# Will this change to a Trainium2 kernel pass its check?

The kernel runs 3 model parts in a row (vith, minicpm2, bitnet) on the 8 cores of one Trainium2 chip. It is written with Tile and Bass and kept as a source tree under src/, which a build step joins into one file. The check builds it, runs it in the instruction-level simulator with the race detector on, and compares the outputs with a reference. The source before the change passes.

## The change

~~~diff
--- a/src/bitnet/ffn.py
+++ b/src/bitnet/ffn.py
@@ -7,29 +7,34 @@
 from src.common.matmul import accumulate
 def tiles():
     return [(f * c.FF_P, min(c.FF_P, FF_OWN - f * c.FF_P)) for f in range(c.FF_TILES)]
-def parts():
-    return [(c.FF_P, slice(0, c.FF_TILES - 1)), (FF_LAST, slice(c.FF_TILES - 1, c.FF_TILES))]
-def product(k, w):
-    nc, h, acc = k.nc, k.buf("b_h2T"), k.bank("mm", (c.FF_P, c.FF_TILES, c.T))
-    for f, (at, n) in enumerate(tiles()):
-        accumulate(nc, acc[:n, f, :], [(k.buf(w)[:, m, at : at + n], h[:, m, :]) for m in range(c.TILES)])
+HALVES = (range(0, 2), range(2, c.FF_TILES))
+def product(k, w, half):
+    nc, h, acc = k.nc, k.buf("b_h2T"), k.bank("mm", (c.FF_P, len(half), c.T))
+    for i, f in enumerate(half):
+        at, n = tiles()[f]
+        accumulate(nc, acc[:n, i, :], [(k.buf(w)[:, m, at : at + n], h[:, m, :]) for m in range(c.TILES)])
     return acc
-def up(k):
-    nc, hid = k.nc, k.buf("b_hid")
-    a, b = (k.scratch((c.FF_P, c.FF_TILES, c.T), F32, "row32", 3) for _ in range(2))
-    gate = product(k, "b_wg")
-    out_proj.spread_rms(k)
-    factor = [(n, f, k.buf("b_rms")[:n, :].unsqueeze(1).broadcast_to([n, f.stop - f.start, c.T])) for n, f in parts()]
-    for n, f, r in factor:
-        nc.vector.scalar_tensor_tensor(a[:n, f, :], gate[:n, f, :], 0.0, r, ALU.max, ALU.mult)
-        nc.scalar.square(a[:n, f, :], a[:n, f, :])
-        nc.vector.tensor_mul(a[:n, f, :], a[:n, f, :], r)
-    rise = product(k, "b_wu")
-    for n, f, r in factor:
-        nc.vector.tensor_mul(hid[:n, f, :], a[:n, f, :], rise[:n, f, :])
-def send(k):
+def parts(half):
+    if half is HALVES[0]:
+        return [(c.FF_P, slice(0, 2), slice(0, 2))]
+    return [(n, slice(i, i + 1), slice(f, f + 1)) for i, (f, n) in enumerate(((2, c.FF_P), (3, FF_LAST)))]
+def up(k, half):
+    nc, hid, n_tiles = k.nc, k.buf("b_hid"), len(half)
+    a = k.scratch((c.FF_P, n_tiles, c.T), F32, "row32", 3)
+    gate = product(k, "b_wg", half)
+    if half is HALVES[0]:
+        out_proj.spread_rms(k)
+    factor = [(n, i, f, k.buf("b_rms")[:n, :].unsqueeze(1).broadcast_to([n, i.stop - i.start, c.T])) for n, i, f in parts(half)]
+    for n, i, f, r in factor:
+        nc.vector.scalar_tensor_tensor(a[:n, i, :], gate[:n, i, :], 0.0, r, ALU.max, ALU.mult)
+        nc.scalar.square(a[:n, i, :], a[:n, i, :])
+        nc.vector.tensor_mul(a[:n, i, :], a[:n, i, :], r)
+    rise = product(k, "b_wu", half)
+    for n, i, f, r in factor:
+        nc.vector.tensor_mul(hid[:n, f, :], a[:n, i, :], rise[:n, i, :])
+def send(k, half):
     moves, every = [], box(k, "A0", CORES, c.FF_TILES, c.T)
-    for n, f in parts():
+    for n, i, f in parts(half):
         flat = lambda t: t.rearrange("p f t -> p (f t)")
         out = every[:n, :, f, :].rearrange("p r f t -> p r (f t)")
         moves.append(gather(out, flat(k.buf("b_hid")[:n, f, :]), "R p f -> S p R f"))
--- a/src/common/down.py
+++ b/src/common/down.py
@@ -1,6 +1,5 @@
-from src.common.dims import BF16, CORES, P
+from src.common.dims import BANK_F32, BF16, CORES, P
 from src.common.matmul import accumulate, accumulate_last, fold
-PAIR = 2
 def plan(arena, cfg, g, first, last):
     arena.buf(f"{cfg.name}_hid{g.name}", (cfg.FF_P, cfg.FF_TILES - 1, g.tokens), BF16, first, last)
     arena.buf(f"{cfg.name}_last{g.name}", (cfg.FF_P, g.tokens), BF16, first, last)
@@ -9,13 +8,15 @@
     return k.buf(f"{cfg.name}_last{g.name}")[:] if last else k.buf(f"{cfg.name}_hid{g.name}")[:, f, :]
 def partial(k, name, moving, w, buffers, part):
     nc, (rows, tokens), n = k.nc, moving[0].shape, part.shape[2]
-    for a in range(0, n, PAIR):
-        bank, acc = k.banks.whole("mm", (P, PAIR, tokens))
-        out = part[:, :, a : a + PAIR, :].rearrange("p s m t -> p m s t")
+    step = BANK_F32 // tokens
+    for a in range(0, n, step):
+        tiles = min(step, n - a)
+        bank, acc = k.banks.whole("mm", (P, tiles, tokens))
+        out = part[:, :, a : a + tiles, :].rearrange("p s m t -> p m s t")
         moved = acc.rearrange("p m (s t) -> p m s t", s=CORES)
         def fill():
             groups = []
-            for m in range(PAIR):
+            for m in range(tiles):
                 cols = slice((a + m) * P, (a + m + 1) * P)
                 groups.append((acc[:, m, :], [(w[:rows, i, cols], x) for i, x in enumerate(moving)]))
             if not a:
@@ -23,12 +24,12 @@
             return [accumulate(nc, *g) for g in groups][-1]
         def move(on_dve):
             return nc.vector.tensor_copy(out, moved) if on_dve else nc.scalar.copy(out, moved)
-        k.pipeline.step(name, (bank, *buffers, part), fill, move)
+        k.pipeline.step(name, (bank, *buffers), fill, move)
         yield
 def project(k, cfg, g, w, w_tile, part):
     moving = [hidden(k, cfg, g, f) for f in range(cfg.FF_TILES)]
     buffers = [k.buf(f"{cfg.name}_{n}{g.name}") for n in ("hid", "last")]
-    yield from partial(k, "down", moving, w, (*buffers, w_tile), part)
+    yield from partial(k, "down", moving, w, (*buffers, w_tile, part), part[:])
 def folded(k, recv):
     tiles, mine = recv.shape[2], recv.shape[3]
     acc = k.bank("ac", (P, tiles, mine))
--- a/src/minicpm2/out_proj.py
+++ b/src/minicpm2/out_proj.py
@@ -4,21 +4,18 @@
 from src.common.residual import add_scaled
 from src.minicpm2.config import C as c
 from src.minicpm2.config import MIX_P, MIX_TILES
-def turn(k, g):
-    mix, out = k.buf(f"m_mix{g.name}"), k.buf(f"m_mixT{g.name}")
-    ps = k.bank("tr", (MIX_P, MIX_TILES, g.tokens), BF16)
-    for t in range(g.chunks):
-        for i in range(MIX_TILES):
-            k.nc.tensor.transpose(ps[:, i, t * P : (t + 1) * P], mix[:, t, i * MIX_P : (i + 1) * MIX_P], k.buf("ident")[:])
-    for i in range(MIX_TILES):
-        by_owner = out[:, i, :].rearrange("p (r t j) -> p t r j", r=CORES, j=OWN)
-        k.copy(by_owner, ps[:, i, :].rearrange("p (t r j) -> p t r j", r=CORES, j=OWN))
-def project(k, g):
-    turn(k, g)
+def project(k, g, t):
+    n = MIX_TILES
+    mix, mixT, w, part = (k.buf(x) for x in (f"m_mix{g.name}", f"m_mixT{t % 2}", "m_wo", "m_sum"))
+    ps = k.bank("tr", (MIX_P, n, P), BF16)
+    for i in range(n):
+        k.nc.tensor.transpose(ps[:, i, :], mix[:, t - g.first, i * MIX_P : (i + 1) * MIX_P], k.buf("ident")[:])
+    k.copy(mixT[:], ps)
     yield
-    mixT, w, part = k.buf(f"m_mixT{g.name}"), k.buf("m_wo"), k.buf("m_sum")
-    yield from down.partial(k, "out", [mixT[:, i, :] for i in range(MIX_TILES)], w, (mixT, w), part)
-    scatter_tiles(k, box(k, f"{g.name}1", CORES, c.TILES, g.mine), part[:])
+    rows = slice((t - g.first) * OWN, (t - g.first + 1) * OWN)
+    yield from down.partial(k, "out", [mixT[:, i, :] for i in range(n)], w, (mixT, w, part), part[:, :, :, rows])
+    if t == g.range[-1]:
+        scatter_tiles(k, box(k, f"{g.name}1", CORES, c.TILES, g.mine), part[:])
 def finish(k, g):
     acc = down.folded(k, box(k, f"{g.name}1", CORES, c.TILES, g.mine))
     add_scaled(k, k.buf(f"m_x1{g.name}")[:], acc, c.Y_SCALE, k.buf(f"m_x{g.name}")[:])
--- a/src/minicpm2/plan.py
+++ b/src/minicpm2/plan.py
@@ -23,7 +23,9 @@
     a.buf("m_sign", (P, 3), F32, "start", "v_attn")
     a.buf("m_wqkv", (P, c.TILES, Q + 2 * K), BF16, "v_qkv", "m_qkvB")
     a.buf("m_wo", (MIX_P, MIX_TILES, c.D), BF16, "v_qkv", "m_ffnA2")
-    a.buf("m_sum", (P, CORES, c.TILES, GROUPS[0].mine), BF16, "m_qkvB", "m_ffnA2")
+    for i in range(2):
+        a.buf(f"m_mixT{i}", (MIX_P, MIX_TILES, P), BF16, "m_qkvA", "m_ffnA2")
+    a.buf("m_sum", (P, CORES, c.TILES, GROUPS[0].mine), BF16, "m_qkvA", "m_ffnA2")
     a.buf("m_wgu", (P, 2, c.TILES, c.FF_TILES * c.FF_P), BF16, "v_out", "b_attn")
     a.buf("m_wdown", (c.FF_P, c.FF_TILES, c.D), BF16, "v_ffnA", "b_out")
     a.buf("m_qA", (P, c.T), BF16, "m_qkvA", "m_qkvB")
@@ -36,7 +38,6 @@
         a.buf(f"m_x{g.name}", (P, c.TILES, n), BF16, arrive, "b_out")
         a.buf(f"m_h{g.name}", (P, c.TILES, n), BF16, arrive, attn)
         a.buf(f"m_mix{g.name}", (P, g.chunks, c.COLS), BF16, attn, out)
-        a.buf(f"m_mixT{g.name}", (MIX_P, MIX_TILES, g.tokens), BF16, out, out)
         a.buf(f"m_x1{g.name}", (P, c.TILES, n), F32, out, leave)
         a.buf(f"m_h2{g.name}", (P, c.TILES, n), BF16, out, ffn)
         down.plan(a, c, g, *{"A": ("m_ffnA", "m_ffnA"), "B": ("m_ffnB2", "b_out")}[g.name])
--- a/src/schedule.py
+++ b/src/schedule.py
@@ -78,7 +78,7 @@
 WINDOWS = [
     900, *[430] * 7,
     *[350] * 3, *[300] * 4,
-    *[400] * 3, *[280] * 4, *[250] * 7,
+    *[400] * 3, *[280] * 4, *[350] * 5,
     800, *[500] * 3, 900, 900, *[500] * 4, 0,
 ]
 def load_later(k, stream):
@@ -86,16 +86,20 @@
     hidden, values, down = (lambda f=f: f(k, stream) for f in (m_plan.load_hidden, b_cache.load_values, b_plan.load_down))
     first, b = (hidden, issue(m_plan.DOWN_LOADS)), b_plan.LOADS
     stream.later(WINDOWS, *first, issue(b[:3]), values, issue(b[3:4]), issue(b[4:5]), issue(b[5:]), down)
+def warm(k, n):
+    for _ in range(n):
+        keep_warm(k, 1)
+        yield
 def vith_middle(k, stream):
     b_cache.load_keys(k, stream)
     stream.issue(m_plan.LOADS + m_plan.OUT_LOADS)
     load_later(k, stream)
-    run(weave(v_attention.run(k), *spread(v_ffn.fold_bias(k), 1)))
+    run(weave(v_attention.run(k), *spread(warm(k, 4), 1, times=4)))
     stream.window()
+    run(v_ffn.fold_bias(k))
     run(v_out_proj.project(k, A))
     run(weave(v_out_proj.normalize(k, A), *spread(v_out_proj.project(k, B), 1)))
-    warm = (call(keep_warm, k, 1) for _ in range(6))
-    run(weave(v_out_proj.normalize(k, B), *spread(chain(*warm), 1, times=3, count=2)))
+    run(weave(v_out_proj.normalize(k, B), *spread(warm(k, 8), 1, times=3, count=3)))
 def vith_to_minicpm2(k, stream):
     scale = m_qkv.scale_weights(k)
     run(weave(v_ffn.run(k, A), *spread(stream.windows(7), 2, times=7), *spread(scale, 1, times=6, count=2)))
@@ -105,34 +109,34 @@
     v_handover.finish(k, B)
     second = m_norm_in.run(k, B)
     run(limit(second, 1))
-    loads = stream.windows(4)
-    run(weave(m_attention.run(k, A), (1, second, 1), (2, second, 0), *spread(loads, 4, times=4)))
+    first = m_out_proj.project(k, A, 0)
+    script = [(1, second, 1), (2, second, 0), *spread(stream.windows(4), 4, times=4), *spread(first, 5, times=4)]
+    run(weave(m_attention.run(k, A), *spread(warm(k, 3), 2, times=3), *script))
 def minicpm2(k, stream):
-    run(m_out_proj.project(k, A))
-    run(weave(m_qkv.heads(k, B), *spread(stream.windows(3), 2, times=3)))
+    run(m_out_proj.project(k, A, 1))
+    run(weave(m_qkv.heads(k, B), *spread(stream.windows(3), 4, times=3)))
+    k.keys = b_cache.turn_keys(k)
+    run(limit(k.keys, 5))
     norms, ffn = m_out_proj.normalize(k, A), m_ffn.run(k, A)
     m_out_proj.finish(k, A)
     run(limit(norms, 1))
     script = [(1, norms, 1), (2, norms, 0), *spread(ffn, 3, times=6), *spread(stream.windows(4), 5, times=4)]
     run(weave(m_attention.run(k, B), *script))
-    loads, scale = stream.windows(7), b_qkv.scale_weights(k)
-    run(weave(ffn, *spread(loads, 1, times=6), *spread(scale, 1, times=7, count=3)))
-    run(loads, scale)
+    loads, scale = stream.windows(5), b_qkv.scale_weights(k)
+    run(weave(ffn, *spread(loads, 1, times=5), *spread(scale, 1, times=7, count=3)))
     m_ffn.send(k, A)
-    run(m_out_proj.project(k, B))
+    run(*(m_out_proj.project(k, B, t) for t in B.range), limit(k.keys, 6))
 def minicpm2_to_bitnet(k, stream):
     run(b_norm_in.run(k))
-    keys = b_cache.turn_keys(k)
     run(m_handover.turn_rows(k, A))
     b_norm_in.send_rows(k)
     m_out_proj.finish(k, B)
-    run(weave(m_out_proj.normalize(k, B), *spread(keys, 1, times=2, count=4)), keys)
-    run(stream.windows(1))
+    run(weave(m_out_proj.normalize(k, B), *spread(k.keys, 1, times=2, count=2)), stream.windows(1))
     b_norm_in.in_order(k)
     b_qkv.run(k)
     b_qkv.send(k)
     ffn = m_ffn.run(k, B)
-    run(weave(limit(ffn, 3), *spread(stream.windows(3), 1, times=3)))
+    run(weave(limit(ffn, 4), *spread(stream.windows(3), 2, times=3)))
     rows = chain(*(v_handover.turn_rows(k, g) for g in (A, B)))
     b_attention.turn_heads(k)
     gpsimd_behind(k, k.buf("b_cols")[:, 0, :])
@@ -140,20 +144,20 @@
     run(weave(b_attention.attend(k), *spread(stream.windows(2), 1, times=2)))
     b_attention.send(k)
     m_handover.store(k, A)
-    run(weave(limit(ffn, 5), *spread(stream.windows(4), 1, times=4)))
+    run(weave(limit(ffn, 3), *spread(stream.windows(4), 1, times=4)), rows)
+    v_handover.send_rows(k)
     b_out_proj.project(k)
     b_out_proj.send(k)
-    run(rows)
-    v_handover.send_rows(k)
+    v_handover.store(k)
     run(ffn)
     m_ffn.send(k, B)
-    v_handover.store(k)
 def bitnet(k, stream):
     b_out_proj.turn(k)
     run(stream.windows(1))
     b_out_proj.inverse_rms(k)
-    b_ffn.up(k)
-    b_ffn.send(k)
+    for half in b_ffn.HALVES:
+        b_ffn.up(k, half)
+        b_ffn.send(k, half)
     m_handover.finish(k, B)
     run(m_handover.turn_rows(k, B))
     m_handover.send_rows(k, B)
~~~

## Review

Which files under src are there, so that the arena, the banks, the pipeline, the boxes and the schedule can be located?

~~~text
$ wc -l src/*
    1 src/NAME
   89 src/bitnet/attention.py
   21 src/bitnet/cache.py
   13 src/bitnet/config.py
   46 src/bitnet/ffn.py
   31 src/bitnet/norm_in.py
   41 src/bitnet/out_proj.py
   51 src/bitnet/plan.py
   29 src/bitnet/qkv.py
   22 src/bitnet/rope.py
  206 src/build.py
   68 src/common/arena.py
   31 src/common/banks.py
   20 src/common/consts.py
   14 src/common/dims.py
   36 src/common/down.py
   73 src/common/exchange.py
   28 src/common/groups.py
   19 src/common/kernel.py
   19 src/common/layer.py
   24 src/common/matmul.py
   57 src/common/norms.py
    3 src/common/order.py
   10 src/common/output.py
   14 src/common/pipeline.py
   21 src/common/residual.py
   26 src/common/root.py
   63 src/common/softmax.py
   84 src/common/stream.py
   20 src/common/transpose.py
   32 src/common/vectors.py
   29 src/common/weave.py
   30 src/main.py
   17 src/minicpm2/attention.py
    6 src/minicpm2/config.py
   33 src/minicpm2/ffn.py
   13 src/minicpm2/handover.py
    9 src/minicpm2/norm_in.py
   29 src/minicpm2/out_proj.py
   48 src/minicpm2/plan.py
   41 src/minicpm2/qkv.py
   40 src/minicpm2/rope.py
  163 src/schedule.py
   23 src/vith/attention.py
    2 src/vith/config.py
   34 src/vith/ffn.py
   18 src/vith/handover.py
   60 src/vith/norm_in.py
   15 src/vith/out_proj.py
   60 src/vith/plan.py
   28 src/vith/qkv.py
 1910 total
~~~

The list showed 51 files, with src/common/arena.py, src/common/banks.py and src/common/exchange.py as the places for memory and transfers. How does the arena place buffers and judge their lifetimes?

~~~text
$ cat -n src/common/arena.py | sed -n '1,68p'
1	import random
2	from dataclasses import dataclass
3	from src.common.dims import P, size
4	LIMIT = 184 * 1024
5	GRAIN = 64
6	ORDERS = 600
7	@dataclass
8	class Buffer:
9	    name: str
10	    shape: tuple
11	    dtype: object
12	    first: int
13	    last: int
14	    over: str = ""
15	    offset: int = -1
16	    held: int = -1
17	    @property
18	    def bytes(self):
19	        n = size(self.dtype)
20	        for d in self.shape[1:]:
21	            n *= d
22	        return -(-n // GRAIN) * GRAIN
23	    def meets(self, other):
24	        return self.first <= max(other.last, other.held) and other.first <= max(self.last, self.held)
25	def fit(order):
26	    done, offsets = [], {}
27	    for b in order:
28	        at = 0
29	        for o in sorted((o for o in done if o.meets(b)), key=lambda o: offsets[o.name]):
30	            if offsets[o.name] - at >= b.bytes:
31	                break
32	            at = max(at, offsets[o.name] + o.bytes)
33	        offsets[b.name] = at
34	        done.append(b)
35	    return offsets
36	class Arena:
37	    def __init__(self, stages):
38	        self.at = {s: i for i, s in enumerate(stages)}
39	        self.buffers, self.tiles, self.pool = {}, {}, None
40	    def buf(self, name, shape, dtype, first, last, over=""):
41	        assert name not in self.buffers and shape[0] <= P, name
42	        b = self.buffers[name] = Buffer(name, tuple(shape), dtype, self.at[first], self.at[last], over)
43	        if over:
44	            base = self.buffers[over]
45	            assert max(base.last, base.held) < b.first and b.bytes <= base.bytes, name
46	            base.held = b.last
47	    def solve(self):
48	        rng, best = random.Random(1), None
49	        for n in range(ORDERS):
50	            noise = {b.name: 1 + (0.6 * rng.random() if n else 0) for b in self.buffers.values()}
51	            order = sorted((b for b in self.buffers.values() if not b.over), key=lambda b: (-b.bytes * noise[b.name], b.first, b.name))
52	            offsets = fit(order)
53	            peak = max(offsets[b.name] + b.bytes for b in order)
54	            if best is None or peak < best[0]:
55	                best = (peak, offsets)
56	            if peak <= LIMIT:
57	                break
58	        self.peak = best[0]
59	        assert self.peak <= LIMIT, f"SBUF plan needs {self.peak} bytes"
60	        for b in self.buffers.values():
61	            b.offset = best[1][b.over or b.name]
62	    def open(self, pool):
63	        self.pool = pool
64	    def tile(self, name):
65	        if name not in self.tiles:
66	            b = self.buffers[name]
67	            self.tiles[name] = self.pool.tile(list(b.shape), b.dtype, name=name, tag=name, offset=b.offset)
68	        return self.tiles[name]
~~~

Nothing has yet shown how the stages follow each other. What is the order of the phases in the schedule before the change?

~~~text
$ cat -n src/schedule.py | sed -n '1,80p'
1	from src.bitnet import attention as b_attention
2	from src.bitnet import cache as b_cache
3	from src.bitnet import ffn as b_ffn
4	from src.bitnet import norm_in as b_norm_in
5	from src.bitnet import out_proj as b_out_proj
6	from src.bitnet import plan as b_plan
7	from src.bitnet import qkv as b_qkv
8	from src.bitnet import rope as b_rope
9	from src.common import consts, vectors
10	from src.common.exchange import Wire
11	from src.common.groups import A, B
12	from src.common.matmul import keep_warm
13	from src.common.order import gpsimd_behind
14	from src.common.pipeline import Pipeline
15	from src.common.stream import Stream
16	from src.common.weave import call, chain, limit, run, spread, weave
17	from src.minicpm2 import attention as m_attention
18	from src.minicpm2 import ffn as m_ffn
19	from src.minicpm2 import handover as m_handover
20	from src.minicpm2 import norm_in as m_norm_in
21	from src.minicpm2 import out_proj as m_out_proj
22	from src.minicpm2 import plan as m_plan
23	from src.minicpm2 import qkv as m_qkv
24	from src.minicpm2 import rope as m_rope
25	from src.minicpm2.config import C as M
26	from src.vith import attention as v_attention
27	from src.vith import ffn as v_ffn
28	from src.vith import handover as v_handover
29	from src.vith import norm_in as v_norm_in
30	from src.vith import out_proj as v_out_proj
31	from src.vith import plan as v_plan
32	from src.vith import qkv as v_qkv
33	from src.vith.config import C as V
34	PHASES = [
35	    "start", "v_qkv", "v_attn", "v_out", "v_ffnA", "v_ffnB",
36	    "m_qkvA", "m_qkvB", "m_ffnA", "m_ffnA2", "m_ffnB", "m_ffnB2", "b_qkv", "b_attn", "b_out", "b_ffn", "end",
37	]
38	DRAM = {"y0": (V.T, V.D), "y1": (M.T, M.D)}
39	SENDS = 25
40	def program(k, stack):
41	    stream, k.pipeline = Stream(k), Pipeline(k)
42	    vith_start(k, stream)
43	    k.wire = Wire(k, stack, SENDS, DRAM)
44	    vith_middle(k, stream)
45	    vith_to_minicpm2(k, stream)
46	    minicpm2(k, stream)
47	    minicpm2_to_bitnet(k, stream)
48	    bitnet(k, stream)
49	def vith_start(k, stream):
50	    pid = k.nc.gpsimd.partition_id()
51	    v_norm_in.load(k)
52	    v_norm_in.load_gains(k)
53	    stream.issue(v_plan.QKV_LOADS)
54	    v_norm_in.load_bias(k)
55	    vectors.load(k)
56	    m_rope.load(k)
57	    b_rope.load(k)
58	    b_out_proj.load_gain(k)
59	    stream.issue(v_plan.LOADS)
60	    v_plan.load_hidden(k, stream)
61	    consts.make(k)
62	    v_norm_in.load_own_rows(k, pid)
63	    stats = [v_norm_in.statistics(k, t) for t in A.range]
64	    for t, (low, r) in zip(A.range, stats):
65	        v_norm_in.apply(k, t, low, r)
66	    stats = [v_norm_in.statistics(k, t) for t in B.range[:1]]
67	    keep_warm(k, 12)
68	    v_norm_in.prepare(k)
69	    run(v_norm_in.turn(k, A, 1))
70	    stats += [v_norm_in.statistics(k, t) for t in B.range[1:]]
71	    for t, (low, r) in zip(B.range, stats):
72	        v_norm_in.apply(k, t, low, r)
73	    vectors.turn(k)
74	    v_qkv.prepare(k)
75	    run(weave(v_qkv.run(k, A), *spread(v_norm_in.turn(k, B, 0), 3, count=3)))
76	    small = chain(*(call(v_norm_in.turn_own_rows, k, g) for g in (A, B)), m_rope.make(k), call(b_rope.make, k))
77	    run(weave(v_qkv.run(k, B), *spread(small, 2)))
78	WINDOWS = [
79	    900, *[430] * 7,
80	    *[350] * 3, *[300] * 4,
~~~

Nothing has yet shown how transfers between cores are ordered. How do box, gather, send and the semaphores work?

~~~text
$ cat -n src/common/exchange.py | sed -n '1,73p'
1	from dataclasses import dataclass
2	from src.common.dims import BF16, F32, P, WORLD
3	BOXES = {
4	    "A0": (P, 3072),
5	    "A1": (P, 3840),
6	    "B0": (P, 3072),
7	    "B1": (P, 3072),
8	    "X": (P, 320),
9	}
10	SCALES = {"A": 0, "B": 32}
11	FLOATS = {"scales": (64, 256), "sums": (8, 96)}
12	def plan(arena, first, last):
13	    for name, (p, cols) in BOXES.items():
14	        arena.buf(f"box_{name}", (p, cols), BF16, first, last)
15	    for name, shape in FLOATS.items():
16	        arena.buf(f"box_{name}", shape, F32, first, last)
17	@dataclass
18	class Move:
19	    out: object
20	    src: object
21	    how: dict
22	def gather(out, src, pattern):
23	    return Move(out, src, dict(repeat=pattern))
24	def scatter(out, src, pattern):
25	    return Move(out, src, dict(rearrange=pattern))
26	class Wire:
27	    def __init__(self, k, stack, sends, dram):
28	        self.dram = {name: k.nc.dram_tensor(name, list(shape), BF16) for name, shape in dram.items()}
29	        boxes = [k.buf(f"box_{name}")[:] for name in (*BOXES, *FLOATS)]
30	        whole = [t[tuple(slice(None) for _ in t.shape)] for t in self.dram.values()]
31	        self.cc = stack.enter_context(k.tc.collective(replica_groups=WORLD, shared_outs=[*boxes, *whole], sems=sends))
32	        self.sems = list(self.cc.sems)
33	    def take(self):
34	        return self.sems.pop(0)
35	    def begin(self, *moves):
36	        return self._add((self.take(), 0, []), moves)
37	    def finish(self, begun, *moves):
38	        sem, total, outs = self._add(begun, moves)
39	        self.cc.wait_inc(sem, total, acquire=outs)
40	    def send(self, *moves):
41	        self.finish(self.begin(*moves))
42	    def _add(self, begun, moves):
43	        sem, total, outs = begun
44	        for m in moves:
45	            total += self.cc.remote_dma_broadcast_einops(m.out, m.src, remote_sem=sem, **m.how)
46	        return sem, total, [*outs, *(m.out for m in moves)]
47	    @property
48	    def sent(self):
49	        return self.cc.last_trigger
50	def box(k, name, *dims):
51	    n, letters = 1, "abcd"[: len(dims)]
52	    for d in dims:
53	        n *= d
54	    v = k.buf(f"box_{name}")[:, :n]
55	    if len(dims) == 1:
56	        return v
57	    sizes = dict(zip(letters[:-1], dims))
58	    return v.rearrange(f"p ({' '.join(letters)}) -> p {' '.join(letters)}", **sizes)
59	def tiles(out, src):
60	    flat = src.rearrange("p m t -> p (m t)")
61	    return gather(out.rearrange("p r m t -> p r (m t)"), flat, "R p f -> S p R f")
62	def scale_row(k, group, n):
63	    at = SCALES[group]
64	    return k.buf("box_scales")[at : at + 1, : n * 8].rearrange("p (r m) -> p r m", m=n)
65	def scales(k, group, row):
66	    return gather(scale_row(k, group, row.shape[1]), row, "R p n -> S p R n")
67	def sums(k, row):
68	    return gather(k.buf("box_sums")[:], row, "R p n -> S (R p) n")
69	def scatter_tiles(k, out, src):
70	    flat = lambda t: t.rearrange("p r m t -> p r (m t)")
71	    k.wire.send(scatter(flat(out), flat(src), "R p S f -> S p R f"))
72	def scatter_mix(k, out, src):
73	    k.wire.send(scatter(out, src, "R (S j) t n -> S (t j) R n"))
~~~

The exchange lines showed one semaphore popped per send from a list of SENDS = 25 (src/schedule.py line 39), and b_ffn.send now runs twice. The change also weaves more generators into the stages. How do weave, spread, limit and run advance a generator, and what happens with entries left over?

~~~text
$ cat -n src/common/weave.py | sed -n '1,29p'
1	def run(*stages):
2	    for s in stages:
3	        for _ in s:
4	            pass
5	def chain(*stages):
6	    for s in stages:
7	        yield from s
8	def call(f, *args):
9	    f(*args)
10	    yield
11	def limit(steps, n):
12	    for _ in range(n):
13	        if next(steps, "end") == "end":
14	            return
15	        yield
16	def weave(main, *script):
17	    at = {}
18	    for n, steps, count in script:
19	        at.setdefault(n, []).append((steps, count))
20	    n = 0
21	    for n, _ in enumerate(main, 1):
22	        for steps, count in at.pop(n, ()):
23	            yield from limit(steps, count or 10**6)
24	        yield
25	    for n in sorted(at):
26	        for steps, count in at[n]:
27	            yield from limit(steps, count or 10**6)
28	def spread(steps, first, every=1, times=100, count=1):
29	    return [(first + i * every, steps, count) for i in range(times)]
~~~

The change moves m_sum and m_mixT to other phases. Which buffers of MiniCPM stand in the plan, and for which phases?

~~~text
$ cat -n src/minicpm2/plan.py | sed -n '1,48p'
1	from src.common import down
2	from src.common.dims import BF16, CHUNKS, CORES, F32, P
3	from src.common.groups import GROUPS
4	from src.common.stream import Load
5	from src.minicpm2.config import C as c
6	from src.minicpm2.config import K, MIX_P, MIX_TILES, Q, TURNED
7	ALL = ("core_a", "core_b", "hbm")
8	SHARDS = {f"minicpm2_{n}": (None, ALL) for n in ("w_q", "w_k", "w_v", "w_gate", "w_up")}
9	SHARDS |= {f"minicpm2_{n}": (ALL, None) for n in ("w_o", "w_down")}
10	VECTORS = [("minicpm2_g_a", c.TILES, P), ("minicpm2_g_m", c.TILES, P)]
11	LOADS = [
12	    Load("m_wqkv", "minicpm2_w_q", cols=(0, Q)),
13	    Load("m_wqkv", "minicpm2_w_k", cols=(Q, Q + K)),
14	    Load("m_wqkv", "minicpm2_w_v", cols=(Q + K, Q + 2 * K)),
15	]
16	OUT_LOADS = [Load("m_wo", "minicpm2_w_o", p=MIX_P)]
17	DOWN_LOADS = [Load("m_wdown", "minicpm2_w_down", p=c.FF_P)]
18	PHASES = {"A": ("v_ffnB", "m_qkvA", "m_qkvB", "m_ffnA", "m_ffnB"), "B": ("m_qkvA", "m_qkvB", "m_ffnA2", "b_attn", "b_out")}
19	def plan(a):
20	    a.buf("m_cs_rows", (P, 2, CHUNKS, TURNED), BF16, "start", "v_attn")
21	    a.buf("m_cs", (P, 2, 2, c.T), BF16, "start", "m_qkvB")
22	    a.buf("m_perm", (P, P), BF16, "start", "m_qkvB")
23	    a.buf("m_sign", (P, 3), F32, "start", "v_attn")
24	    a.buf("m_wqkv", (P, c.TILES, Q + 2 * K), BF16, "v_qkv", "m_qkvB")
25	    a.buf("m_wo", (MIX_P, MIX_TILES, c.D), BF16, "v_qkv", "m_ffnA2")
26	    a.buf("m_sum", (P, CORES, c.TILES, GROUPS[0].mine), BF16, "m_qkvB", "m_ffnA2")
27	    a.buf("m_wgu", (P, 2, c.TILES, c.FF_TILES * c.FF_P), BF16, "v_out", "b_attn")
28	    a.buf("m_wdown", (c.FF_P, c.FF_TILES, c.D), BF16, "v_ffnA", "b_out")
29	    a.buf("m_qA", (P, c.T), BF16, "m_qkvA", "m_qkvB")
30	    a.buf("m_qB", (c.HD, c.T), BF16, "m_qkvA", "m_qkvB")
31	    a.buf("m_kk", (P, c.T), BF16, "m_qkvA", "m_qkvB")
32	    a.buf("m_v", (P, CHUNKS, c.HD), BF16, "m_qkvA", "m_qkvB")
33	    a.buf("m_part", (P, CORES, c.TILES, GROUPS[0].mine), BF16, "m_ffnA", "b_out")
34	    for g in GROUPS:
35	        n, (arrive, attn, out, ffn, leave) = g.mine, PHASES[g.name]
36	        a.buf(f"m_x{g.name}", (P, c.TILES, n), BF16, arrive, "b_out")
37	        a.buf(f"m_h{g.name}", (P, c.TILES, n), BF16, arrive, attn)
38	        a.buf(f"m_mix{g.name}", (P, g.chunks, c.COLS), BF16, attn, out)
39	        a.buf(f"m_mixT{g.name}", (MIX_P, MIX_TILES, g.tokens), BF16, out, out)
40	        a.buf(f"m_x1{g.name}", (P, c.TILES, n), F32, out, leave)
41	        a.buf(f"m_h2{g.name}", (P, c.TILES, n), BF16, out, ffn)
42	        down.plan(a, c, g, *{"A": ("m_ffnA", "m_ffnA"), "B": ("m_ffnB2", "b_out")}[g.name])
43	        a.buf(f"m_y{g.name}", (P, c.TILES, n), BF16, leave, "b_ffn")
44	        a.buf(f"m_rows{g.name}", (n, c.D + (1024 if g is GROUPS[0] else 0)), BF16, leave, "b_ffn")
45	def load_hidden(k, stream):
46	    tile = k.buf("m_wgu")
47	    copies = [(tile[:, i], k.ins[n].rearrange("(k p) n -> p k n", p=P)) for i, n in enumerate(("minicpm2_w_gate", "minicpm2_w_up"))]
48	    stream.fill(tile, copies)
~~~

Semaphore supply is open: one hazard is a semaphore list that runs dry when b_ffn.send is called twice. Which lines in src call send, begin or root.send?

~~~text
$ grep -rnE 'wire\.(begin|send|take|sent|cc)|root\.send|scatter_(tiles|mix)\(|output\.|send(_rows)?\(k|\.sent|last_trigger' src
src/minicpm2/handover.py:10:def send_rows(k, g):
src/minicpm2/handover.py:11:    output.send_rows(k, "y1", (g, k.buf(f"m_rows{g.name}")[:, : c.D]))
src/minicpm2/handover.py:13:    output.store_rows(k, k.outs[1], "y1", g, g)
src/minicpm2/norm_in.py:8:    begun = k.wire.begin(tiles(box(k, f"{g.name}0", CORES, n, g.mine), x))
src/minicpm2/ffn.py:30:def send(k, g):
src/minicpm2/ffn.py:31:    scatter_tiles(k, arrived(k, g), k.buf("m_part")[:])
src/minicpm2/out_proj.py:21:    scatter_tiles(k, box(k, f"{g.name}1", CORES, c.TILES, g.mine), part[:])
src/minicpm2/out_proj.py:28:    begun = k.wire.begin(tiles(box(k, f"{g.name}0", CORES, c.TILES, g.mine), h2))
src/schedule.py:121:    m_ffn.send(k, A)
src/schedule.py:127:    b_norm_in.send_rows(k)
src/schedule.py:133:    b_qkv.send(k)
src/schedule.py:139:    m_handover.send_rows(k, A)
src/schedule.py:141:    b_attention.send(k)
src/schedule.py:145:    b_out_proj.send(k)
src/schedule.py:147:    v_handover.send_rows(k)
src/schedule.py:149:    m_ffn.send(k, B)
src/schedule.py:156:    b_ffn.send(k)
src/schedule.py:159:    m_handover.send_rows(k, B)
src/common/output.py:3:def send_rows(k, name, *groups):
src/common/output.py:7:    root.send(k, [(place(t), rows[i * OWN : (i + 1) * OWN, :]) for g, rows in groups for i, t in enumerate(g.range)])
src/common/root.py:9:def send(k, moves, own=True):
src/common/root.py:10:    sem, cc = k.wire.take(), k.wire.cc
src/common/exchange.py:49:        return self.cc.last_trigger
src/common/exchange.py:69:def scatter_tiles(k, out, src):
src/common/exchange.py:71:    k.wire.send(scatter(flat(out), flat(src), "R p S f -> S p R f"))
src/common/exchange.py:72:def scatter_mix(k, out, src):
src/common/exchange.py:73:    k.wire.send(scatter(out, src, "R (S j) t n -> S (t j) R n"))
src/vith/handover.py:15:def send_rows(k):
src/vith/handover.py:16:    output.send_rows(k, "y0", *((g, k.buf(f"v_rows{g.name}")[:]) for g in GROUPS))
src/vith/handover.py:18:    output.store_rows(k, k.outs[0], "y0", GROUPS[0], GROUPS[-1])
src/vith/attention.py:19:            send(k, g)
src/vith/attention.py:21:def send(k, g):
src/vith/attention.py:23:    scatter_mix(k, out, k.buf(f"v_mix{g.name}")[:])
src/vith/ffn.py:34:    scatter_tiles(k, box(k, f"{g.name}1", CORES, c.TILES, g.mine), part[:])
src/vith/out_proj.py:12:    begun = k.wire.begin(tiles(box(k, f"{g.name}0", CORES, c.TILES, g.mine), h2))
src/bitnet/norm_in.py:15:    begun = k.wire.begin(tiles(box(k, "A0", CORES, n, OWN), h))
src/bitnet/norm_in.py:22:def send_rows(k):
src/bitnet/norm_in.py:25:    k.wire.send(scatter(box(k, "X", Q_OWN), rows, "R j (S n) -> S (R j) n"))
src/bitnet/attention.py:87:def send(k):
src/bitnet/attention.py:89:    k.wire.send(gather(box(k, "A0", CORES, COLS), flat, "R p f -> S p R f"))
(47 lines in all)
~~~

The earlier lines did not show the BitNet buffers. Which phases hold the targets of the keys, b_wqkv and the other BitNet tiles?

~~~text
$ cat -n src/bitnet/plan.py | sed -n '1,51p'
1	from src.bitnet.config import C as c
2	from src.bitnet.config import FF_LAST, FF_OWN, IN_TILES, KV, KV_OWN, PAIRS, PAST, Q_OWN, SEQ
3	from src.common.dims import BF16, CORES, F32, OWN, P
4	from src.common.stream import Load
5	ALL = ("core_a", "core_b", "hbm")
6	SHARDS = {f"bitnet_{n}": (None, ALL) for n in ("w_q", "w_k", "w_v", "w_o", "w_gate", "w_up", "w_down")}
7	SHARDS |= {f"bitnet_{n}": (ALL, None, None, None) for n in ("k_past", "v_past")}
8	SHARDS["bitnet_g_m"] = (ALL,)
9	VECTORS = [("bitnet_g_a", c.TILES, P)]
10	LOADS = [
11	    Load("b_wqkv", "bitnet_w_q", cols=(0, Q_OWN)),
12	    Load("b_wqkv", "bitnet_w_k", cols=(Q_OWN, Q_OWN + KV_OWN)),
13	    Load("b_wqkv", "bitnet_w_v", cols=(Q_OWN + KV_OWN, Q_OWN + 2 * KV_OWN)),
14	    Load("b_wo", "bitnet_w_o"),
15	    Load("b_wg", "bitnet_w_gate", "(p k) n -> p k n"),
16	    Load("b_wu", "bitnet_w_up", "(p k) n -> p k n"),
17	]
18	def plan(a):
19	    a.buf("b_kn", (P, PAIRS // 4, 4, c.HD), BF16, "v_qkv", "m_ffnB")
20	    a.buf("b_kT", (P, PAIRS, PAST), BF16, "m_ffnB", "b_attn")
21	    a.buf("b_vn", (PAST, PAIRS, c.HD), BF16, "m_qkvB", "b_attn")
22	    a.buf("b_wqkv", (P, c.TILES, Q_OWN + 2 * KV_OWN), BF16, "m_qkvA", "b_qkv")
23	    a.buf("b_wo", (P, c.TILES, Q_OWN), BF16, "m_ffnA", "b_out")
24	    a.buf("b_wg", (P, c.TILES, FF_OWN), BF16, "m_ffnB2", "b_ffn")
25	    a.buf("b_wu", (P, c.TILES, FF_OWN), BF16, "b_attn", "b_ffn")
26	    a.buf("b_wd", (c.FF_P, CORES, c.FF_TILES, Q_OWN), BF16, "b_attn", "end")
27	    a.buf("b_rope", (P, P), BF16, "start", "b_attn")
28	    a.buf("b_gm", (c.T, Q_OWN), BF16, "start", "b_out")
29	    a.buf("b_rms", (P, c.T), F32, "b_out", "b_ffn")
30	    a.buf("b_rms_diag", (c.T, c.T), F32, "b_out", "b_ffn")
31	    a.buf("b_cs_row", (2, P), BF16, "start", "v_attn")
32	    a.buf("b_cs", (P, 2), F32, "start", "v_attn")
33	    a.buf("b_h", (P, IN_TILES, OWN), BF16, "m_ffnB", "b_qkv")
34	    a.buf("b_hT", (P, IN_TILES, c.T), BF16, "m_ffnB", "b_qkv")
35	    a.buf("b_qkv", (c.T, Q_OWN + 2 * KV_OWN), BF16, "m_ffnB", "b_attn")
36	    a.buf("b_cols", (P, c.HEADS + 2 * KV, SEQ), BF16, "b_attn", "b_attn")
37	    a.buf("b_turned", (P, c.HEADS + KV, SEQ), BF16, "b_attn", "b_attn")
38	    a.buf("b_mix", (P, c.HEADS, SEQ), BF16, "b_attn", "b_out")
39	    a.buf("b_mixT", (P, c.HEADS, c.T), BF16, "b_out", "b_out")
40	    a.buf("b_x1", (c.T, Q_OWN), F32, "b_out", "end")
41	    a.buf("b_x1h", (c.T, Q_OWN), BF16, "b_out", "b_ffn")
42	    a.buf("b_ssq", (c.T, 1), F32, "b_out", "b_ffn")
43	    a.buf("b_h2T", (P, c.TILES, c.T), BF16, "b_out", "b_ffn")
44	    a.buf("b_hid", (c.FF_P, c.FF_TILES, c.T), BF16, "b_ffn", "end")
45	    a.buf("b_y2", (c.T, Q_OWN), BF16, "end", "end")
46	def load_down(k, stream):
47	    tile, full = k.buf("b_wd"), c.FF_P * (c.FF_TILES - 1)
48	    rows = k.ins["bitnet_w_down"].rearrange("(r l) n -> r l n", r=CORES)
49	    copies = [(tile[:, :, f, :], rows[:, f * c.FF_P : (f + 1) * c.FF_P, :].rearrange("r p n -> p r n")) for f in range(c.FF_TILES - 1)]
50	    copies.append((tile[:FF_LAST, :, c.FF_TILES - 1, :], rows[:, full:, :].rearrange("r p n -> p r n")))
51	    stream.fill(tile, copies)
~~~

The key turning now starts in m_qkvB and is limited to 5 + 6 + 4 = 15 steps. How many steps does turn_keys yield, and which buffers and banks does it use?

~~~text
$ cat -n src/bitnet/cache.py | sed -n '1,21p'
1	from src.bitnet.config import PAIRS, PAST
2	from src.common.dims import BF16, P
3	RUN = 4
4	PART = PAST // RUN
5	def load_keys(k, stream):
6	    tile = k.buf("b_kn")
7	    src = k.ins["bitnet_k_past"].rearrange("b h s e -> (b h s) e").rearrange("(g p i) e -> p g i e", p=P, i=RUN)
8	    stream.fill(tile, [(tile[:], src)])
9	def load_values(k, stream):
10	    tile = k.buf("b_vn")
11	    src = k.ins["bitnet_v_past"].rearrange("b h (c i) e -> i c (b h) e", i=RUN)
12	    stream.fill(tile, [(tile[i * PART : (i + 1) * PART, :, :], src[i]) for i in range(RUN)])
13	def turn_keys(k):
14	    kn, kT = k.buf("b_kn"), k.buf("b_kT")
15	    for g in range(PAIRS // RUN):
16	        ps = k.bank("sc", (P, RUN, P), BF16)
17	        for i in range(RUN):
18	            k.nc.tensor.transpose(ps[:, i, :], kn[:, g, i, :], k.buf("ident")[:])
19	        out = kT[:, g * RUN : (g + 1) * RUN, :].rearrange("e a (i c) -> e i a c", i=RUN)
20	        k.copy(out, ps.rearrange("e i (a c) -> e i a c", a=RUN))
21	        yield
~~~

The plan places b_kT from m_ffnB only, while turn_keys now writes it before. The number of turn_keys steps is PAIRS // 4. What are PAIRS and PAST in src/bitnet/config.py?

~~~text
$ grep -rnE . src/bitnet/config.py
1:from src.common.dims import CORES
2:from src.common.layer import Layer
3:C = Layer("bitnet", T=96, D=2560, HEADS=20, HD=128, FF_P=128, FF_TILES=4, EPS=1e-6, SCALE=0.088388348)
4:IN_TILES = 12
5:KV = 5
6:GROUP = C.HEADS // KV
7:SEQ = C.T // CORES
8:PAST = 128
9:PAIRS = SEQ * KV
10:Q_OWN, KV_OWN = C.D // CORES, KV * C.HD // CORES
11:FF_OWN = 3456 // CORES
12:FF_LAST = FF_OWN - 3 * C.FF_P
13:SENDERS = C.T // 16
~~~

PAIRS = 12 times 5 = 60 gives 15 key steps, equal to 5 + 6 + 4. It is also open how Tile treats a tile placed by offset over an older tile. Which lines in the library handle the offset of a pool tile and its overlap or release?

~~~text
$ grep -rnE 'offset.*(overlap|release|alias)|(overlap|alias).*(tile|offset)|released|manual.*offset' docs
(library or docs, not printed)
~~~

docs/trainium-docs/programming-models/02-tile.md line 48 describes tiles with offsets. What exactly does an overlapping first write wait for, and what if the older tile is used later?

~~~text
$ cat -n docs/trainium-docs/programming-models/02-tile.md | sed -n '44,60p'
(library or docs, not printed)
~~~

The page says that a first write waits for the last use of every tile written earlier on its bytes. m_wo is held for v_qkv to m_ffnA2, b_kT takes 60 x 128 x 2 = 15360 bytes from m_ffnB. Their phases do not meet, so they may share bytes. Does the check stop on a cycle between them?

## Verdict

1. The change starts turn_keys in minicpm2, before attention B and both later out projections. Before, it started in minicpm2_to_bitnet. src/bitnet/plan.py line 20 is unchanged: b_kT is placed for m_ffnB to b_attn.
2. Buffer.meets (arena.py 23) lets tiles of disjoint phases share bytes. m_wo ends at m_ffnA2 and is still read by project(k, B, t) after the first key turns. That the order taken puts them on shared bytes is likely, but was not worked out.
3. By the Tile page, the first write of overlapping bytes waits for the last use of the older tile. The early key copy thus waits for matmuls of project B, which stand behind work that needs the engine of that copy: a cycle.
4. Closed: sends rise from 24 to 25, equal to SENDS; keys take 5 + 6 + 4 = 15 = 60 // 4 steps; part stays in buffers.
5. Open: box A0 in two sends. The cycle weighs most.

Forecast: deadlock.

## The check

~~~text
tile_stack_vith_minicpm2_bitnet.py: 49 modules, 1762 lines
E   concourse.bass_interp.DeadlockException: Deadlock detected!
E   Tile sc_2210 (needed by I-2211, InstMatmult from src/bitnet/cache.py:18) is waiting for a slot of tag 'sc' (without tag= or offset=, a tile's tag is its name) of pool 'psum_sc' (bufs=3); all of that tag's slots are held by sc_2192, sc_2198, sc_2204.
E   Tile b_kT_2191 (needed by I-2203, InstTensorCopy from src/common/kernel.py:19) is waiting for a slot of tag 'b_kT' (without tag= or offset=, a tile's tag is its name) of pool 'arena' (bufs=1); live tiles on the bytes of that tag's free slots: m_kk_1718, m_mixT0_1956, m_mixT1_2035, m_qA_1824, m_qB_1823, m_sum_1957, m_v_1821.
E   If the tiles on a line above must be live at the same time, raise bufs= for their tag or give some of them another tag.
E   If tiles on the same bytes must be live at the same time, give one of them other bytes, for example with offset= or a larger ring window.
Core 0 deadlocked waiting for tile slot sc_2210 (space=PSUM, bytes=262144, tag=Some("sc_psum_sc_104")) in I-2211
Core 0 deadlocked waiting for tile slot b_kT_2191 (space=SB, bytes=1966080, tag=Some("b_kT_arena_95")) in I-2203
Core 0 deadlocked waiting for tile slot b_kT_2191 (space=SB, bytes=1966080, tag=Some("b_kT_arena_95")) in I-2197
(cores stuck: [0]; every core's waits and its program are in check.log)
1 failed
~~~

## Finding the cause

The result is a deadlock, but it does not show the cycle between b_kT and m_wo that was asked about: the build stops on b_kT, with live tiles m_kk, m_mixT0, m_mixT1, m_qA, m_qB, m_sum and m_v on its bytes. The verdict had named m_wo, which is not in the list. Does the build pass once b_kT is planned from m_qkvB on?

The scheduler refuses a cycle: b_kT_2191 waits for bytes that m_kk, m_qA, m_qB, m_v, m_sum, m_mixT0 and m_mixT1 still hold, and sc_2210 (src/bitnet/cache.py line 18) waits behind it for banks that only the copies into b_kT free. The change set this off with k.keys = b_cache.turn_keys(k) and run(limit(k.keys, 5)) right after m_qkv.heads(k, B), before attention of B and the projections of B, which come later in the schedule. src/bitnet/plan.py line 20 still plans b_kT from m_ffnB, so the arena may place it on tiles whose last phase is m_qkvB (m_kk, m_qA, m_qB, m_v) or m_ffnA2 (m_sum, m_mixT0, m_mixT1). A first phase of m_qkvB would cover the early write of b_kT.

~~~diff
--- a/src/bitnet/plan.py
+++ b/src/bitnet/plan.py
@@ -17,7 +17,7 @@
 ]
 def plan(a):
     a.buf("b_kn", (P, PAIRS // 4, 4, c.HD), BF16, "v_qkv", "m_ffnB")
-    a.buf("b_kT", (P, PAIRS, PAST), BF16, "m_ffnB", "b_attn")
+    a.buf("b_kT", (P, PAIRS, PAST), BF16, "m_qkvB", "b_attn")
     a.buf("b_vn", (PAST, PAIRS, c.HD), BF16, "m_qkvB", "b_attn")
     a.buf("b_wqkv", (P, c.TILES, Q_OWN + 2 * KV_OWN), BF16, "m_qkvA", "b_qkv")
     a.buf("b_wo", (P, c.TILES, Q_OWN), BF16, "m_ffnA", "b_out")
~~~

The arena likely still finds an order within 184 KiB, b_kT likely gets bytes of its own from m_qkvB on, and the build likely passes this point and the check should pass. The largest remaining risk is m_wgu, planned until b_attn, whose last read of group B now comes after the ViT rows and b_out_proj.project.

~~~text
tile_stack_vith_minicpm2_bitnet.py: 49 modules, 1762 lines
Relative error of output 0 in the simulator: 3.502e-03
Relative error of output 1 in the simulator: 3.964e-03
Relative error of output 2 in the simulator: 6.576e-03
1 passed
~~~

## Why

The change starts b_cache.turn_keys right after m_qkv.heads(k, B), while src/bitnet/plan.py line 20 still planned b_kT from m_ffnB. The arena could therefore lay b_kT over tiles planned until m_qkvB or m_ffnA2. The build's scheduler stopped with b_kT waiting for bytes on which m_kk, m_qA, m_qB, m_v, m_sum, m_mixT0 and m_mixT1 were live; attention B and the projections of B come after those first key turns. Another key transpose waited for a slot of sc, all three of which were held. With b_kT planned from m_qkvB, the one edit between the two runs, the check passed.

In these runs, turning the keys held where the first write of b_kT fell within its planned phases, and deadlocked where that write came before them.

Read before the verdict: src/common/arena.py:1-68, src/schedule.py:1-80, src/common/exchange.py:1-73, src/common/weave.py:1-29, src/minicpm2/plan.py:1-48, src/bitnet/plan.py:1-51, src/bitnet/cache.py:1-21, docs/trainium-docs/programming-models/02-tile.md:44-60.
